# Will this change to a Trainium2 kernel pass its check?

The kernel runs 3 model parts in a row (fnetb, mingru, cerebras) on the 8 cores of one Trainium2 chip. It is written with Tile and Bass and kept as a source tree under src/, which a build step joins into one file. The check builds it, runs it in the instruction-level simulator with the race detector on, and compares the outputs with a reference. The source before the change passes.

## The change

~~~diff
--- a/src/cerebras/mix.py
+++ b/src/cerebras/mix.py
@@ -16,8 +16,7 @@
             for s in (2 * half, 2 * half + 1):
                 lhsT, rhs = mem["values"][:, q, 128 * s : 128 * s + 128], mem["weights_t"][:, s, 4 * q : 4 * q + 4]
                 ins = c.PE.matmul(out[:, 4 * q : 4 * q + 4], lhsT=lhsT, rhs=rhs, start=False, stop=q == 47 and s == 3, skip_group_check=True)
-    c.marks["mixed"] = c.pe, c.pe.by(ins)
-    wait(c.DVE, *c.pe.now)
+    wait(c.DVE, c.pe, c.pe.by(ins))
     v = c.dve.by(c.DVE.tensor_copy(mem["mix_t"][:], out[:, 0:192]))
     c.holds(c.pe, *c.names("new_v", "spread", "values", "weights_t"), out)
     c.holds(c.dve, mem["mix_t"], out)
@@ -28,5 +27,6 @@
     wait(c.POOL, *c.links.ends.now)
     wait(c.POOL, c.dve, mixed)
     c.links.gather(c.links.mix, mem["all_mix"][:], mem["mix_t"][:], settle=False)
+    c.marks["mix sent"] = c.links.cast.now
     c.holds(c.pool, mem["mix_t"], mem["all_mix"])
 
--- a/src/cerebras/out.py
+++ b/src/cerebras/out.py
@@ -23,10 +23,10 @@
     wait(c.DVE, c.pe, summed)
     c.DVE.tensor_copy(x[:, 0:96].bitcast(BF), out)
     v = c.dve.by(c.DVE.bn_stats(x[:, 96:102], out))
-    c.marks["summed"] = c.dve, v
     c.dve.by(c.DVE.tensor_copy(mem["x_own"][:], out))
     wait(c.POOL, c.dve, v)
     c.links.gather(c.links.x, mem["all_x"][:], x[:])
+    c.marks["x sent"] = c.links.cast.now
     c.holds(c.dve, x, mem["x_own"], c.bank[0])
     c.holds(c.pool, x, mem["all_x"])
 
--- a/src/common/stream.py
+++ b/src/common/stream.py
@@ -1,12 +1,12 @@
 from src.common.arena import REGION
 from src.common.tick import Tick, wait, waits
 UNIT, UNITS, DEPTH = 1536, REGION["ring"][1] // 1536, 6
-RUN, SHORT = 1536, 512
+RUN = 1536
 PART = 2048
-def cut(out, source, most):
+def cut(out, source):
     shape = out.shape
     n, d = (1, shape[1]) if len(shape) == 2 else shape[1:]
-    run = most if 2 * d > most else None
+    run = RUN if 2 * d > RUN else None
     if len(shape) == 2:
         k = -(-2 * d // PART)
         return [(out[:, i * d // k : (i + 1) * d // k], source[:, i * d // k : (i + 1) * d // k], run) for i in range(k)]
@@ -22,7 +22,7 @@
     def __init__(self, core):
         self.core, self.ticks = core, [Tick(core.tc, f"load{i}") for i in range(DEPTH)]
         self.rows, self.loads, self.by_name, self.next, self.head, self.issued = [], [], {}, 0, 0, 0
-        self.flown, self.run = [], RUN
+        self.flown = []
         self.placed = {}
     def list(self, rows):
         for row in rows:
@@ -37,8 +37,6 @@
             self.rows.append(load)
             self.loads.append(load)
             self.by_name[name] = load
-    def cut_at(self, run):
-        self.run = run
     def pump(self):
         while self.next < len(self.rows) and self.write(self.rows[self.next]):
             self.next += 1
@@ -59,7 +57,7 @@
         return True
     def fly(self, out, source, tensor, free):
         c, raised = self.core, []
-        for to, piece, run in cut(out, source, self.run):
+        for to, piece, run in cut(out, source):
             tick = self.ticks[len(self.flown) % DEPTH]
             if len(self.flown) >= DEPTH:
                 wait(c.SP, *self.flown[-DEPTH])
--- a/src/plan.py
+++ b/src/plan.py
@@ -1,7 +1,6 @@
 from src.cerebras import config as cerebras_config
 from src.cerebras import plan as cerebras
 from src.common import columns, consts, shared
-from src.common.stream import RUN, SHORT
 from src.common.tick import wait
 from src.fnetb import config as fnetb_config
 from src.fnetb import plan as fnetb
@@ -27,6 +26,6 @@
     rows = [lambda: wait(core.SP, *core.table[2].now), *tables, *early_rows, *(row for pair in zip(first, small) for row in pair), *first[len(small) :]]
     rows += [*gates[1:], *keys(2, 4), *y, *o, *keys(4, 7), *gated[:2], *early(0, 2), *keys(7, 10), *gated[2:], *gated_down, *early(2, 8)]
     rows += [*keys(10, 16), *later(8, 10), *heads[:6], *later(10, 12), *heads[6:], *later(12, 16), *dense[:4]]
-    rows += [("mixed",), lambda: core.stream.cut_at(SHORT), *dense[4:7], ("summed",), *dense[7:9], lambda: core.stream.cut_at(RUN), *dense[9:]]
+    rows += [("mix sent",), *dense[4:5], ("x sent",), *dense[5:]]
     core.stream.list(rows)
 
~~~

## Review

The change moves the stream's gates from the marks "mixed" and "summed" to "mix sent" and "x sent", and drops the shorter run of 512. The first question is how src/common/stream.py handles a mark row, a load row and the waits on SP.

~~~text
$ cat -n src/common/stream.py | sed -n '1,80p'
1	from src.common.arena import REGION
2	from src.common.tick import Tick, wait, waits
3	UNIT, UNITS, DEPTH = 1536, REGION["ring"][1] // 1536, 6
4	RUN, SHORT = 1536, 512
5	PART = 2048
6	def cut(out, source, most):
7	    shape = out.shape
8	    n, d = (1, shape[1]) if len(shape) == 2 else shape[1:]
9	    run = most if 2 * d > most else None
10	    if len(shape) == 2:
11	        k = -(-2 * d // PART)
12	        return [(out[:, i * d // k : (i + 1) * d // k], source[:, i * d // k : (i + 1) * d // k], run) for i in range(k)]
13	    if run:
14	        return [(out[:, i, :], source[:, i, :], run) for i in range(n)]
15	    step = -(-n // -(-2 * n * d // PART))
16	    return [(out[:, i : min(i + step, n), :], source[:, i : min(i + step, n), :], None) for i in range(0, n, step)]
17	class Load:
18	    def __init__(self, name, source, shape, units, at):
19	        self.name, self.source, self.shape, self.units, self.at = name, source, shape, units, at
20	        self.tensor, self.landed, self.freed = None, [], None
21	class Stream:
22	    def __init__(self, core):
23	        self.core, self.ticks = core, [Tick(core.tc, f"load{i}") for i in range(DEPTH)]
24	        self.rows, self.loads, self.by_name, self.next, self.head, self.issued = [], [], {}, 0, 0, 0
25	        self.flown, self.run = [], RUN
26	        self.placed = {}
27	    def list(self, rows):
28	        for row in rows:
29	            if callable(row) or len(row) != 4:
30	                self.rows.append(row)
31	                continue
32	            name, source, shape, units = row
33	            if self.head % UNITS + units > UNITS:
34	                self.head += UNITS - self.head % UNITS
35	            load = Load(name, source, shape, units, self.head)
36	            self.head += units
37	            self.rows.append(load)
38	            self.loads.append(load)
39	            self.by_name[name] = load
40	    def cut_at(self, run):
41	        self.run = run
42	    def pump(self):
43	        while self.next < len(self.rows) and self.write(self.rows[self.next]):
44	            self.next += 1
45	    def write(self, row):
46	        c = self.core
47	        if isinstance(row, Load):
48	            return self.ring_load(row)
49	        if callable(row):
50	            row()
51	            return True
52	        if len(row) == 1:
53	            if row[0] in c.marks:
54	                wait(c.SP, *c.marks[row[0]])
55	            return row[0] in c.marks
56	        if row[4] not in c.free:
57	            return False
58	        self.placed[row[0]] = self.fly(row[3], row[1], row[2], c.free[row[4]])
59	        return True
60	    def fly(self, out, source, tensor, free):
61	        c, raised = self.core, []
62	        for to, piece, run in cut(out, source, self.run):
63	            tick = self.ticks[len(self.flown) % DEPTH]
64	            if len(self.flown) >= DEPTH:
65	                wait(c.SP, *self.flown[-DEPTH])
66	            waits(c.SP, free)
67	            self.flown.append((tick, tick.by(c.SP.dma_start(out=to, in_=piece, max_dma_last_dim=run), 16)))
68	            raised.append(self.flown[-1])
69	            c.holds(tick, tensor)
70	        return raised
71	    def ring_load(self, load):
72	        c, i = self.core, self.issued
73	        over = [x for x in self.loads[:i] if x.at < load.at + load.units - UNITS and x.at + x.units > load.at - UNITS]
74	        if any(x.freed is None for x in over):
75	            return False
76	        load.tensor = c.mem.place(load.name, "ring", load.at % UNITS * UNIT, load.shape)
77	        load.landed = self.fly(load.tensor[:], load.source, load.tensor, [(c.pe, max(x.freed for x in over))] if over else [])
78	        self.issued += 1
79	        return True
80	    def use(self, *names):
~~~

A mark row calls wait on SP with the mark's items unpacked once it exists, and a Load row waits for freed ring units; the reads are guarded by the PE count in freed. Next: what do Tick.now, by, wait and waits do in src/common/tick.py?

~~~text
$ cat -n src/common/tick.py | sed -n '1,70p'
1	class Tick:
2	    def __init__(self, tc, name, fresh=False):
3	        self.sem = tc.alloc_semaphore(name, fresh=fresh)
4	        self.name, self.n, self.base, self.seen = name, 0, 0, {}
5	    def by(self, ins, k=1):
6	        ins.then_inc(self.sem, k)
7	        self.n += k
8	        return self.n
9	    def arrives(self, k):
10	        self.n += k
11	        return self.n
12	    @property
13	    def now(self):
14	        return self, self.n
15	def wait(eng, tick, value):
16	    if value > max(tick.base, tick.seen.get(id(eng), 0)):
17	        eng.wait_ge(tick.sem, value - tick.base)
18	        tick.seen[id(eng)] = value
19	def waits(eng, pairs):
20	    for tick, value in pairs:
21	        wait(eng, tick, value)
~~~

The tick lines show wait skipping a value already met by seen or base and otherwise emitting wait_ge. Where are marks, cast, the pumps and the links used over the whole of src?

~~~text
$ grep -rnE 'marks|\.cast|pump\(|cut_at|SHORT|settle|links\.|\.ends' src
src/schedule.py:38:    v = c.links.to_root(i, lambda r: c.parts[i][r // 2][128 * (r % 2) : 128 * (r % 2) + 128, :], c.mem["keep"][:])
src/schedule.py:44:    c.stream.pump()
src/schedule.py:49:    c.links.greet(c.table[5].now)
src/schedule.py:63:    c.stream.pump()
src/schedule.py:67:    c.stream.pump()
src/schedule.py:88:    c.stream.pump()
src/schedule.py:105:    joined = carry.join(c, scan.ends(c))
src/schedule.py:108:    c.stream.pump()
src/schedule.py:115:    c.stream.pump()
src/schedule.py:124:    c.stream.pump()
src/schedule.py:128:    c.stream.pump()
src/schedule.py:136:    wait(c.POOL, *c.links.cast.now)
src/schedule.py:140:    c.stream.pump()
src/schedule.py:142:    c.links.fan_out(c.links.rows, c.mem["row_in"][:], lambda r: of(keep[:], r))
src/schedule.py:146:    v = c.links.fan_out(c.links.stats, c.mem["stat_in"][:, 0:4], lambda r: of(stat, r), (c.links.rows, c.links.stats))
src/schedule.py:148:    c.sliced = c.links.swap(c.links.slices, lambda h: x_slice[64 * h : 64 * h + 64, :], lambda r: row_in[:, 192 * (r % 4) : 192 * (r % 4) + 192])
src/schedule.py:154:    c.stream.pump()
src/schedule.py:157:    c.stream.pump()
src/schedule.py:167:    c.stream.pump()
src/schedule.py:175:    c.stream.pump()
src/schedule.py:178:    c.stream.pump()
src/common/sums.py:24:        wait(eng, *c.links.sent.now)
src/common/sums.py:28:    c.links.to_pair(c.links.pair[e], c.links.sent, into[:], out[:])
src/common/sums.py:32:    wait(c.PE, *c.links.pair[e].now)
src/common/sums.py:42:    c.links.to_pair(c.links.shared[e], c.links.lent, xt[:, 1], xt[:, 0])
src/common/sums.py:44:    return [ready, [c.links.shared[e].now]]
src/common/flip.py:21:        wait(eng, *c.links.lent.now)
src/common/core.py:23:        self.marks = {}
src/common/stream.py:4:RUN, SHORT = 1536, 512
src/common/stream.py:40:    def cut_at(self, run):
src/common/stream.py:42:    def pump(self):
src/common/stream.py:53:            if row[0] in c.marks:
src/common/stream.py:54:                wait(c.SP, *c.marks[row[0]])
src/common/stream.py:55:            return row[0] in c.marks
src/common/exchange.py:20:        self.sent, self.lent, self.cast, self.read = (tick(n) for n in ("sent", "lent", "cast", "read"))
src/common/exchange.py:22:        self.ends, self.mix, self.x = (tick(n) for n in ("ends_in", "mix_in", "x_in"))
src/common/exchange.py:36:    def gather(self, arrived, theirs, mine, settle=True, pattern="R p f -> S p R f"):
src/common/exchange.py:38:        G.remote_dma_broadcast_einops(theirs, mine, arrived.sem, self.cast.sem, repeat=pattern)
src/common/exchange.py:39:        self.cast.arrives(G.remote_dma_broadcast_local_sem_inc)
src/common/exchange.py:41:        if settle:
(59 lines in all)
~~~

The grep printed 40 of 59 lines: marks live in core.py, and cast is a Tick created at exchange.py line 20. How does src/common/exchange.py count cast, and who else adds to it?

~~~text
$ cat -n src/common/exchange.py | sed -n '1,80p'
1	from concourse.libnrt import PhysicalAddress
2	from concourse.replica_groups import get_dma_mask_from_physical, logical_to_physical_core_id
3	from src.common.tick import Tick, wait
4	ARMS = 128
5	def route(arm, rank):
6	    there = PhysicalAddress.from_phys(logical_to_physical_core_id(arm.logical - arm.logical % 8 + rank))
7	    return dict(pid=there.pnc, routing_id=there.rid, dma_engine_mask=get_dma_mask_from_physical(arm.pa.phys, there.phys))
8	def engines(to):
9	    return bin(to["dma_engine_mask"]).count("1")
10	def share_out(arm, rank):
11	    to, narrow = route(arm, rank), min(route(arm, r)["dma_engine_mask"] for r in range(8))
12	    if to["dma_engine_mask"] != narrow:
13	        to["dma_engine_mask"] &= ~narrow
14	    assert engines(to) == 8, to
15	    return to
16	class Links:
17	    def __init__(self, core):
18	        tick = lambda name: Tick(core.tc, name, fresh=True)
19	        self.core = core
20	        self.sent, self.lent, self.cast, self.read = (tick(n) for n in ("sent", "lent", "cast", "read"))
21	        self.pair, self.shared = ([tick(f"{n}{e}") for e in range(4)] for n in ("pair", "shared"))
22	        self.ends, self.mix, self.x = (tick(n) for n in ("ends_in", "mix_in", "x_in"))
23	        self.shares = tick("shares_in")
24	        self.rows, self.stats, self.slices = (tick(n) for n in ("rows_in", "stats_in", "slices_in"))
25	        self.hello = tick("hello")
26	        self.root = [tick(f"root{i}") for i in range(3)]
27	        self.reads = dict.fromkeys(range(8), 0)
28	        self.waited = dict.fromkeys(range(8), 0)
29	    def to_pair(self, arrived, read, theirs, mine):
30	        c = self.core
31	        for arm in c.POOL.switch_core_id(n=ARMS):
32	            c.POOL.remote_dma(theirs, mine, arrived.sem, read.sem, **route(arm, arm.logical % 8 ^ 1))
33	        arrived.arrives(16)
34	        read.arrives(16)
35	        return c.pool.by(c.POOL.nop())
36	    def gather(self, arrived, theirs, mine, settle=True, pattern="R p f -> S p R f"):
37	        c, G = self.core, self.core.POOL
38	        G.remote_dma_broadcast_einops(theirs, mine, arrived.sem, self.cast.sem, repeat=pattern)
39	        self.cast.arrives(G.remote_dma_broadcast_local_sem_inc)
40	        arrived.arrives(16)
41	        if settle:
42	            wait(G, *self.cast.now)
43	        c.pool.by(G.nop())
44	    def deal(self, arrived, theirs, mine):
45	        c, G = self.core, self.core.POOL
46	        G.remote_dma_broadcast_einops(theirs, mine, arrived.sem, self.cast.sem, rearrange="R p (S f) -> S p R f")
47	        self.cast.arrives(G.remote_dma_broadcast_local_sem_inc)
48	        arrived.arrives(16)
49	        wait(G, *self.cast.now)
50	        c.pool.by(G.nop())
51	    def arms(self, send, landed=None):
52	        c, after = self.core, dict(self.reads)
53	        for arm in c.POOL.switch_core_id(n=ARMS):
54	            rank = arm.logical % 8
55	            after[rank] = self.reads[rank] + send(arm, rank)
56	            if landed:
57	                if after[rank] > self.waited[rank]:
58	                    c.POOL.wait_ge(self.read.sem, after[rank])
59	                landed(rank)
60	        self.reads = after
61	        if landed:
62	            self.waited = dict(after)
63	        return c.pool.by(c.POOL.nop())
64	    def transfer(self, arm, rank, arrived, theirs, mine, by=route):
65	        to = by(arm, rank)
66	        self.core.POOL.remote_dma(theirs, mine, arrived.sem, self.read.sem, **to)
67	        return engines(to)
68	    def fan_out(self, arrived, theirs, mine, await_=()):
69	        G, transfer = self.core.POOL, self.transfer
70	        def send(arm, rank):
71	            return sum(transfer(arm, r, arrived, theirs, mine(r), share_out) for r in range(8)) if rank == 0 else 0
72	        def landed(rank):
73	            for tick in await_:
74	                G.wait_ge(tick.sem, 8)
75	        return self.arms(send, landed if await_ else None)
76	    def swap(self, arrived, theirs, mine):
77	        send = lambda arm, rank: sum(self.transfer(arm, r, arrived, theirs(rank % 2), mine(r)) for r in (rank, rank ^ 1))
78	        return self.arms(send, lambda rank: self.core.POOL.wait_ge(arrived.sem, 32))
79	    def to_root(self, i, theirs, mine):
80	        G, arrived = self.core.POOL, self.root[i]
~~~

The class shows gather and deal both add to one semaphore cast, and with settle=False gather puts no wait on cast after the broadcast. Hazards to check: the SP wait on cast met by mixed increments; cast cleared or rebased; marks missing at the pump; SP wait blocking other DMA; ring bytes. Where are gather, deal and cast used?

~~~text
$ grep -rnE 'gather\(|deal\(|\.cast\b|settle' src
src/schedule.py:136:    wait(c.POOL, *c.links.cast.now)
src/common/exchange.py:20:        self.sent, self.lent, self.cast, self.read = (tick(n) for n in ("sent", "lent", "cast", "read"))
src/common/exchange.py:36:    def gather(self, arrived, theirs, mine, settle=True, pattern="R p f -> S p R f"):
src/common/exchange.py:38:        G.remote_dma_broadcast_einops(theirs, mine, arrived.sem, self.cast.sem, repeat=pattern)
src/common/exchange.py:39:        self.cast.arrives(G.remote_dma_broadcast_local_sem_inc)
src/common/exchange.py:41:        if settle:
src/common/exchange.py:42:            wait(G, *self.cast.now)
src/common/exchange.py:44:    def deal(self, arrived, theirs, mine):
src/common/exchange.py:46:        G.remote_dma_broadcast_einops(theirs, mine, arrived.sem, self.cast.sem, rearrange="R p (S f) -> S p R f")
src/common/exchange.py:47:        self.cast.arrives(G.remote_dma_broadcast_local_sem_inc)
src/common/exchange.py:49:        wait(G, *self.cast.now)
src/mingru/carry.py:26:    c.links.gather(c.links.ends, mem["steps_t"][:, 1, :], mem["step_t"][:], False, "R p f -> S (R p) f")
src/cerebras/mix.py:30:    c.links.gather(c.links.mix, mem["all_mix"][:], mem["mix_t"][:], settle=False)
src/cerebras/dense.py:50:    c.links.deal(c.links.shares, c.mem["came"][:], out[:])
src/cerebras/out.py:29:    c.links.gather(c.links.x, mem["all_x"][:], x[:])
~~~

The grep lists four broadcasts adding to cast: carry.py line 26 and mix.py line 30 without settling, out.py line 29 settling, dense.py line 50 with its own wait; schedule.py line 136 holds another POOL wait. In what order does the schedule run them, and where do the pumps fall?

~~~text
$ cat -n src/schedule.py | sed -n '84,163p'
84	    return sums.share(c, e, xt, flipped)
85	def gates_part(c):
86	    mem = c.mem
87	    summed = sums.receive(c, 1)
88	    c.stream.pump()
89	    c.keys.flip("a")
90	    kept = finish.rows(c, norm.stats(c, norm.halves(c), fnetb.EPS, True, summed, quick=True))
91	    c.keys.flip("aaaaaa")
92	    counted = finish.mean_square(c, kept, mingru.EPS)
93	    c.keys.flip("a")
94	    warm(c, 26)
95	    flipped = flip(c, mem["xt1"], [(c.dve, norm.diagonal(c, counted))], mem["keep"], mem["diag"], mingru.GAIN)
96	    c.keys.flip("dddd")
97	    ready = sums.share(c, 1, mem["xt1"], flipped)
98	    send_rows(c, 0)
99	    c.holds(c.dve, mem["keep"])
100	    c.holds(c.act, mem["keep"])
101	    preload(c, F.Sigmoid)
102	    gates.forget_and_feed(c, mem["xt1"], 0, ready[0])
103	    begun = sides.begin(c, mem["xt1"])
104	    gates.forget_and_feed(c, mem["xt1"], 1, ready[1])
105	    joined = carry.join(c, scan.ends(c))
106	    sided = sides.end(c, mem["xt1"], begun)
107	    carry.exchange(c, joined)
108	    c.stream.pump()
109	    c.late = Late(c.ACT, c.rank_on_act)
110	    prepared = trail.prepare(c, sided)
111	    c.keys.flip("aaaaaaaa")
112	    received = carry.receive(c)
113	    c.keys.flip("aaaaa")
114	    counts = trail.trail(c, carry.combine(c, received), prepared)
115	    c.stream.pump()
116	    product = lambda s: out.product(c, s, "go", 6, lambda f: (c.dve, counts[s, f]), "out_bias")
117	    sums.send(c, 2, product(1))
118	    preload(c, F.Sqrt)
119	    product(0)
120	def gated_part(c):
121	    mem = c.mem
122	    c.keys.flip("adada")
123	    summed = sums.receive(c, 2)
124	    c.stream.pump()
125	    wait(c.ACT, *c.rows_sent)
126	    ready = turn_over(c, 2, summed, mingru.EPS, False, mem["xt0"], mingru.MLP_GAIN, keep=mem["keep"], idle=16, function=F.Silu)
127	    counts = gated.up(c, mem["xt0"], ready)
128	    c.stream.pump()
129	    product = lambda s: out.product(c, s, "md", 8, lambda f: (c.dve, counts[f // 2, s]))
130	    sums.send(c, 3, product(1))
131	    product(0)
132	    c.keys.flip("adadada")
133	def hand_over(c):
134	    summed = sums.receive(c, 3)
135	    a, d = sums.copy(c, 0, c.mem["keep"], [n for _, n in summed])
136	    wait(c.POOL, *c.links.cast.now)
137	    wait(c.POOL, c.act, a)
138	    wait(c.POOL, c.dve, d)
139	    keep = c.mem["keep"]
140	    c.stream.pump()
141	    of = lambda t, r: t[64 * (r % 2) : 64 * (r % 2) + 64]
142	    c.links.fan_out(c.links.rows, c.mem["row_in"][:], lambda r: of(keep[:], r))
143	    counted = norm.stats(c, [keep[:, 0:384], keep[:, 384:768]], cerebras.EPS, True, [(c.act, a), (c.dve, d)])
144	    wait(c.POOL, *counted[0])
145	    stat = c.mem["stat"][:, 0:4]
146	    v = c.links.fan_out(c.links.stats, c.mem["stat_in"][:, 0:4], lambda r: of(stat, r), (c.links.rows, c.links.stats))
147	    x_slice, row_in = c.mem["x_slice"], c.mem["row_in"]
148	    c.sliced = c.links.swap(c.links.slices, lambda h: x_slice[64 * h : 64 * h + 64, :], lambda r: row_in[:, 192 * (r % 4) : 192 * (r % 4) + 192])
149	    c.holds(c.pool, *c.names("keep", "row_in", "x_slice", "stat", "stat_in"))
150	    c.holds(c.dve, keep)
151	    return v
152	def attention(c, arrived):
153	    mem = c.mem
154	    c.stream.pump()
155	    c.keys.flip("aaaaaaaddad")
156	    assert c.keys.n == BANKS
157	    c.stream.pump()
158	    normalized = intake.normalize(c, arrived)
159	    warm(c, 24)
160	    ready = intake.flip(c, normalized)
161	    warm(c, 6)
162	    q, k = heads.query_and_key(c, ready)
163	    preload(c, F.Exp)
~~~

The schedule waits for cast on POOL at line 136 before the attention part, so the ends broadcast is settled there; pumps fall at lines 140, 154 and 157. What do the remaining lines of the attention part do, and where do mix, out and dense run relative to the later pumps at lines 167, 175 and 178?

~~~text
$ cat -n src/schedule.py | sed -n '152,215p'
152	def attention(c, arrived):
153	    mem = c.mem
154	    c.stream.pump()
155	    c.keys.flip("aaaaaaaddad")
156	    assert c.keys.n == BANKS
157	    c.stream.pump()
158	    normalized = intake.normalize(c, arrived)
159	    warm(c, 24)
160	    ready = intake.flip(c, normalized)
161	    warm(c, 6)
162	    q, k = heads.query_and_key(c, ready)
163	    preload(c, F.Exp)
164	    multiplied = scores.multiply(c, q, k)
165	    scored = scores.cached(c, c.keys, q)
166	    new = scores.new(c, multiplied)
167	    c.stream.pump()
168	    d, a, spread = weights.rows(c, scored, new)
169	    v = heads.value(c)
170	    ready = weights.columns(c, d, a)
171	    mix.new(c, spread, v)
172	    mixed = mix.cached(c, ready)
173	    preload(c, F.Sqrt)
174	    mix.exchange(c, mixed)
175	    c.stream.pump()
176	def dense_part(c):
177	    output.exchange(c, output.project(c))
178	    c.stream.pump()
179	    c.holds(c.pool, *c.parts[0])
180	    send_rows(c, 1)
181	    warm(c, 90)
182	    ready = widen.flip(c, widen.normalize(c))
183	    preload(c, F.Gelu_apprx_tanh)
184	    warm(c, 12)
185	    dense.exchange(c, dense.shares(c, ready))
186	    c.holds(c.pool, *c.parts[1])
187	    warm(c, 30)
188	    last.finish(c, dense.total(c), c.third)
~~~

The schedule runs mix.exchange and pumps at line 175, then out's exchange and pumps at line 178, and deal comes later at line 185, so on POOL the order is ends, mix, x, shares. The hazard that weighs most is now SP waiting for mix's share of cast while x's broadcast adds to it. What waits stand before the mix broadcast on POOL in src/cerebras/mix.py?

~~~text
$ cat -n src/cerebras/mix.py | sed -n '1,40p'
1	from src.common.tick import wait, waits
2	def new(core, spread, valued):
3	    c, mem = core, core.mem
4	    wait(c.PE, c.dve, spread)
5	    wait(c.PE, c.act, valued)
6	    for i in range(3):
7	        to = c.bank[1][:, 0:192].rearrange("p (b h) -> p h b", h=3)[:, i]
8	        c.PE.matmul(to, lhsT=mem["new_v"][:, 128 * i : 128 * i + 128], rhs=mem["spread"][:, i, :], start=i == 0, stop=False, skip_group_check=True)
9	def cached(core, ready):
10	    c, mem, out = core, core.mem, core.bank[1]
11	    order = [(i, half) for half in (0, 1) for i in (0, 1, 2)] + [(i, half) for i in range(3, 16) for half in (0, 1)]
12	    for i, half in order:
13	        wait(c.PE, c.dve, ready[half])
14	        waits(c.PE, c.stream.placed[f"value{i}"])
15	        for q in range(3 * i, 3 * i + 3):
16	            for s in (2 * half, 2 * half + 1):
17	                lhsT, rhs = mem["values"][:, q, 128 * s : 128 * s + 128], mem["weights_t"][:, s, 4 * q : 4 * q + 4]
18	                ins = c.PE.matmul(out[:, 4 * q : 4 * q + 4], lhsT=lhsT, rhs=rhs, start=False, stop=q == 47 and s == 3, skip_group_check=True)
19	    c.marks["mixed"] = c.pe, c.pe.by(ins)
20	    wait(c.DVE, *c.pe.now)
21	    v = c.dve.by(c.DVE.tensor_copy(mem["mix_t"][:], out[:, 0:192]))
22	    c.holds(c.pe, *c.names("new_v", "spread", "values", "weights_t"), out)
23	    c.holds(c.dve, mem["mix_t"], out)
24	    return v
25	def exchange(core, mixed):
26	    c, mem = core, core.mem
27	    waits(c.POOL, [c.links.sent.now, c.links.lent.now])
28	    wait(c.POOL, *c.links.ends.now)
29	    wait(c.POOL, c.dve, mixed)
30	    c.links.gather(c.links.mix, mem["all_mix"][:], mem["mix_t"][:], settle=False)
31	    c.holds(c.pool, mem["mix_t"], mem["all_mix"])
~~~

The lines show POOL waits for links.ends at mix.py line 28. What waits stand on POOL before the x broadcast in src/cerebras/out.py, and does any of them order it after mix's count on cast?

~~~text
$ cat -n src/cerebras/out.py | sed -n '1,40p'
1	from src.common.arena import BF
2	from src.common.ready import warm
3	from src.common.tick import wait
4	def project(core):
5	    c, mem, out = core, core.mem, core.bank[0][:, 0:192]
6	    w = c.stream.use("co")
7	    wait(c.PE, c.pool, c.sliced)
8	    c.PE.matmul(out, lhsT=mem["ident"][:], rhs=mem["x_slice"][:], start=True, stop=False)
9	    c.PE.matmul(out, lhsT=mem["ones"][:], rhs=mem["o_bias"][:], start=False, stop=False)
10	    warm(c, 40)
11	    wait(c.PE, *c.links.mix.now)
12	    for head in range(12):
13	        g, i = divmod(head, 3)
14	        lhsT = mem["all_mix"][:, 2 * g : 2 * g + 2, :].rearrange("p r (b h) -> p h (r b)", h=3)[:, i]
15	        ins = c.PE.matmul(out, lhsT=lhsT, rhs=w[:, head, :], start=False, stop=head == 11)
16	    v = c.pe.by(ins)
17	    c.stream.free("co")
18	    c.holds(c.pe, *c.names("ident", "x_slice", "ones", "o_bias", "all_mix"), c.bank[0])
19	    return v
20	def exchange(core, summed):
21	    c, mem, x = core, core.mem, core.mem["x_sent"]
22	    out = c.bank[0][:, 0:192]
23	    wait(c.DVE, c.pe, summed)
24	    c.DVE.tensor_copy(x[:, 0:96].bitcast(BF), out)
25	    v = c.dve.by(c.DVE.bn_stats(x[:, 96:102], out))
26	    c.marks["summed"] = c.dve, v
27	    c.dve.by(c.DVE.tensor_copy(mem["x_own"][:], out))
28	    wait(c.POOL, c.dve, v)
29	    c.links.gather(c.links.x, mem["all_x"][:], x[:])
30	    c.holds(c.dve, x, mem["x_own"], c.bank[0])
31	    c.holds(c.pool, x, mem["all_x"])
~~~

The lines show no wait on cast between mix.py line 30 and the x broadcast at out.py line 29; mix arrivals are awaited on PE at out.py line 11. When is base on a Tick moved in src/common/core.py, and does the count for cast that SP waits for stay in step with the semaphore?

~~~text
$ cat -n src/common/core.py | sed -n '1,75p'
1	from src.common.arena import Arena
2	from src.common.columns import Columns
3	from src.common.exchange import Links
4	from src.common.stream import Stream
5	from src.common.tick import Tick
6	class Core:
7	    def __init__(self, tc, ins, outs):
8	        self.tc, self.nc, self.ins, self.outs = tc, tc.nc, ins, outs
9	        nc = tc.nc
10	        self.PE, self.ACT, self.DVE, self.POOL, self.SP = nc.tensor, nc.scalar, nc.vector, nc.gpsimd, nc.sync
11	        self.pe, self.act, self.dve, self.pool = (Tick(tc, n) for n in ("pe", "act", "dve", "pool"))
12	        self.first, self.early, self.small, self.last = (Tick(tc, n) for n in ("first", "early", "small", "last"))
13	        self.table = [Tick(tc, f"table{i}") for i in range(7)]
14	        self.mem = Arena(nc)
15	        self.bank = self.mem.banks
16	        self.columns = Columns(self)
17	        self.stream = Stream(self)
18	        self.links = Links(self)
19	        self.listed = [self.pe, self.act, self.dve, self.pool, self.first, self.early, self.small, self.last]
20	        self.listed += self.table + self.stream.ticks
21	        self.together = [self.first, self.early, self.small, self.last, *self.table]
22	        self.free = {}
23	        self.marks = {}
24	        self.evacuated = [[] for _ in range(8)]
25	        self.kept = 0
26	        self.held = {}
27	    def section(self, name):
28	        return Section(self, name)
29	    def holds(self, tick, *tensors):
30	        assert tick.n > tick.base, tick.name
31	        self.held.update({(id(t), tick.name): (tick, tick.n, t) for t in tensors})
32	    def names(self, *names):
33	        return [self.mem[n] for n in names]
34	class Section:
35	    def __init__(self, core, name):
36	        self.core, self.name = core, name
37	    def __enter__(self):
38	        c = self.core
39	        for t in c.listed:
40	            t.base, t.seen = t.n, {}
41	        self.done, c.held = {}, {}
42	        self.ctx = c.tc.tile_critical(name=self.name, done=self.done)
43	        return self.ctx.__enter__()
44	    def __exit__(self, *error):
45	        c = self.core
46	        for tick, n, t in c.held.values():
47	            n = tick.n if tick in c.together else n
48	            self.done.setdefault((tick.sem, n - tick.base), []).append(t[:])
49	        for t in c.listed:
50	            if t.n > t.base:
51	                self.done.setdefault((t.sem, t.n - t.base), [])
52	        return self.ctx.__exit__(*error)
~~~

Core.py lines 37 to 52 move base only for ticks in listed at section entry, and cast is not among them, so cast keeps its base. Do the docs state how a wait below the final count of a semaphore is judged when several transfers add to it?

~~~text
$ grep -rnE 'SemaphoreRace|which (DMA|transfer|increment)|(DMAs|transfers|sends) .{0,60}(same|one|share).{0,20}semaphore|semaphore.{0,100}(two|several|both|multiple) (DMA|transfer|send|producer)' docs
(library or docs, not printed)
~~~

05-dma-engines.md line 152 says that with two transfers in flight on one semaphore a wait for the first one's full count can be met early by the second. Do the lines around it say how the simulator treats that and whether an order removes it?

~~~text
$ cat -n docs/trainium-docs/engines/05-dma-engines.md | sed -n '148,158p'
(library or docs, not printed)
~~~

The doc lines answered that two transfers in flight on one semaphore can fill the first one's count early; they give no ordering rule for the simulator. Does the detector report SP's wait for mix's count on cast?

## Verdict

1. The change makes SP wait for cast after the mix broadcast, loads dense[4:5], waits for cast after the x broadcast, then loads the rest, with runs of 1536. Before, SP waited for PE and DVE counts.
2. Missing mark or deadlock: each mark is set in its exchange, before the pumps at schedule.py lines 175 and 178. The wait at mix.py lines 27 to 29 names sent, lent, ends and DVE, no SP load. Closed on these lines.
3. Base: core.py lines 39 to 40 rebase the listed ticks, and cast is not listed. Closed.
4. Ring bytes: stream.py lines 73 to 77 and 66 still wait for the PE count of the freed loads. Closed.
5. Mixed increments, the heaviest risk: ends, mix, x and shares add to the one cast (exchange.py lines 38 and 46). Ends is settled at schedule.py line 136. Mix has settle=False (mix.py line 30), so POOL starts x (out.py line 29) without waiting for mix's count. PE waits for mix arrivals at out.py line 11, on this core's own inbox, which does not show that its sends to the others are done. The old waits on cast, all on POOL, asked for the total after ends (schedule.py line 136), after x (exchange.py line 42) and after shares (line 49). SP's new wait asks for ends plus mix, which early x increments can fill. 05-dma-engines.md line 152 describes this; the simulator's rule was not read, so the report is likely.
6. The second wait asks for the total, and deal follows x's settle (line 42).

Forecast: semaphore race.

## The check

~~~text
tile_stack_fnetb_mingru_cerebras.py: 51 modules, 1744 lines
E   concourse.bass_interp.WorkerRaceCondition: Worker process crashed during simulation: 1 (exit code 1), 2 (exit code 1), 4 (exit code 1), 5 (exit code 1), 6 (exit code 1), 7 (exit code 1), 8 (exit code 1)
E   Worker 1 raised bass_rust.SemaphoreRace: Pool (I-7263) increments semaphore 124 from 32 to 48 and is not ordered after SP (I-7225)'s wait for it >= 32, which can be met by Pool (I-7221) (incremented it to 32) and also by this update: on hardware the wait may pass after either.
E   (The other workers' errors are in this exception's `raised`, and on stderr.)
1 failed
~~~

## Finding the cause

The detector answered yes: semaphore 124 goes from 32 to 48 by Pool I-7263, unordered with SP I-7225's wait for 32, which Pool I-7221 also meets. Does check.log show a different count or pair of instructions for the other workers?

~~~text
$ grep -rnE 'SemaphoreRace|RaceCondition|Semaphore|semaphore' check.log
29:bass_rust.SemaphoreRace: Pool (I-7263) increments semaphore 124 from 32 to 48 and is not ordered after SP (I-7225)'s wait for it >= 32, which can be met by Pool (I-7221) (incremented it to 32) and also by this update: on hardware the wait may pass after either.
43:bass_rust.SemaphoreRace: Pool (I-7263) increments semaphore 124 from 32 to 48 and is not ordered after SP (I-7225)'s wait for it >= 32, which can be met by Pool (I-7221) (incremented it to 32) and also by this update: on hardware the wait may pass after either.
57:bass_rust.SemaphoreRace: Pool (I-7263) increments semaphore 124 from 32 to 48 and is not ordered after SP (I-7225)'s wait for it >= 32, which can be met by Pool (I-7221) (incremented it to 32) and also by this update: on hardware the wait may pass after either.
71:bass_rust.SemaphoreRace: Pool (I-7263) increments semaphore 124 from 32 to 48 and is not ordered after SP (I-7225)'s wait for it >= 32, which can be met by Pool (I-7221) (incremented it to 32) and also by this update: on hardware the wait may pass after either.
85:bass_rust.SemaphoreRace: Pool (I-7263) increments semaphore 124 from 32 to 48 and is not ordered after SP (I-7225)'s wait for it >= 32, which can be met by Pool (I-7221) (incremented it to 32) and also by this update: on hardware the wait may pass after either.
99:bass_rust.SemaphoreRace: Pool (I-7263) increments semaphore 124 from 32 to 48 and is not ordered after SP (I-7225)'s wait for it >= 32, which can be met by Pool (I-7221) (incremented it to 32) and also by this update: on hardware the wait may pass after either.
113:bass_rust.SemaphoreRace: Pool (I-7263) increments semaphore 124 from 32 to 48 and is not ordered after SP (I-7225)'s wait for it >= 32, which can be met by Pool (I-7221) (incremented it to 32) and also by this update: on hardware the wait may pass after either.
127:E   concourse.bass_interp.WorkerRaceCondition: Worker process crashed during simulation: 1 (exit code 1), 2 (exit code 1), 4 (exit code 1), 5 (exit code 1), 6 (exit code 1), 7 (exit code 1), 8 (exit code 1)
128:E   Worker 1 raised bass_rust.SemaphoreRace: Pool (I-7263) increments semaphore 124 from 32 to 48 and is not ordered after SP (I-7225)'s wait for it >= 32, which can be met by Pool (I-7221) (incremented it to 32) and also by this update: on hardware the wait may pass after either.
~~~

What are the exact lines of the changed exchange in src/cerebras/out.py, in which POOL issues the x broadcast?

~~~text
$ cat -n src/cerebras/out.py | sed -n '18,34p'
18	    c.holds(c.pe, *c.names("ident", "x_slice", "ones", "o_bias", "all_mix"), c.bank[0])
19	    return v
20	def exchange(core, summed):
21	    c, mem, x = core, core.mem, core.mem["x_sent"]
22	    out = c.bank[0][:, 0:192]
23	    wait(c.DVE, c.pe, summed)
24	    c.DVE.tensor_copy(x[:, 0:96].bitcast(BF), out)
25	    v = c.dve.by(c.DVE.bn_stats(x[:, 96:102], out))
26	    c.dve.by(c.DVE.tensor_copy(mem["x_own"][:], out))
27	    wait(c.POOL, c.dve, v)
28	    c.links.gather(c.links.x, mem["all_x"][:], x[:])
29	    c.marks["x sent"] = c.links.cast.now
30	    c.holds(c.dve, x, mem["x_own"], c.bank[0])
31	    c.holds(c.pool, x, mem["all_x"])
~~~

Check.log shows seven workers reporting the same pair, Pool I-7263 raising 124 from 32 to 48 and SP I-7225 waiting for 32, and out.py line 28 issues x with no wait on cast since the mix broadcast. Does a POOL wait for mix's count ahead of that line remove the report?

Semaphore 124 is likely cast: two settled or started broadcasts, ends and mix, make 32, and x makes 48. gather at mix.py has settle=False, so POOL passes the mix broadcast and at out.py line 28 issues x with line 27's wait for DVE alone in front, since nothing in exchange waits for cast before it. PE's wait for mix arrivals does not prove that this core's own sends are done. The change added the mark "mix sent" in mix.py and the row in plan.py that makes SP wait for cast at 32 (I-7225). Early increments of x (I-7263) can therefore fill a count that mix (I-7221) has not completed. Before the change POOL waited for the total of 48, which needs every increment.

~~~diff
--- a/src/cerebras/out.py
+++ b/src/cerebras/out.py
@@ -24,6 +24,7 @@
     c.DVE.tensor_copy(x[:, 0:96].bitcast(BF), out)
     v = c.dve.by(c.DVE.bn_stats(x[:, 96:102], out))
     c.dve.by(c.DVE.tensor_copy(mem["x_own"][:], out))
+    wait(c.POOL, *c.links.cast.now)
     wait(c.POOL, c.dve, v)
     c.links.gather(c.links.x, mem["all_x"][:], x[:])
     c.marks["x sent"] = c.links.cast.now
~~~

The kernel likely passes: POOL starts x after mix's 16 increments have brought cast to 32, so SP's wait for 32 is met by mix alone. SP's later wait for 48 likely needs no more, because deal follows gather's own settling wait on POOL. The loads keep their new gates and run length.

~~~text
tile_stack_fnetb_mingru_cerebras.py: 51 modules, 1745 lines
Relative error of output 0 in the simulator: 3.646e-03
Relative error of output 1 in the simulator: 6.452e-03
Relative error of output 2 in the simulator: 7.542e-03
1 passed
~~~

## Why

In src/cerebras/mix.py, gather sends mix with settle=False, so POOL issues x in src/cerebras/out.py without waiting for mix's count on cast, to which both add. Through the mark "mix sent", the change made SP wait for that count. The check raised SemaphoreRace: SP's wait for semaphore 124 at 32 could be met by Pool I-7221 and also by I-7263, which raises it to 48. No message names 124 as cast, but one added POOL wait on cast before x, with nothing else altered, made the check pass.

In these runs, SP's wait for the count after mix failed where POOL issued x without waiting for that count and held where POOL waited for it first; the source before, which has no wait for that count, passed.

Read before the verdict: src/common/stream.py:1-80, src/common/tick.py:1-70, src/common/exchange.py:1-80, src/schedule.py:84-163, src/schedule.py:152-215, src/cerebras/mix.py:1-40, src/cerebras/out.py:1-40, src/common/core.py:1-75, docs/trainium-docs/engines/05-dma-engines.md:148-158.
